# Will this change to a Trainium2 kernel pass its check?

The kernel runs 3 model parts in a row (llama1b, internvit, internlm) on the 8 cores of one Trainium2 chip. It is written with Tile and Bass and kept as a source tree under src/, which a build step joins into one file. The check builds it, runs it in the instruction-level simulator with the race detector on, and compares the outputs with a reference. The source before the change passes.

## The change

~~~diff
--- /dev/null
+++ b/src/common/ping.py
@@ -0,0 +1,20 @@
+from concourse.replica_groups import get_cc_xor_peer_info
+from src.common.lanes import Gate
+def ping(e, order):
+    e.ping_n = getattr(e, "ping_n", 0) + 1
+    e.pings = {r: Gate(e.tc, f"ping{e.ping_n}_{r}", []) for r in range(1, 8)}
+    if not hasattr(e, "ping_said"):
+        e.ping_said = Gate(e.tc, "pingsaid", [])
+    for r in e.pings:
+        e.pings[r].raise_by(1)
+    g = e.nc.gpsimd
+    for arm in g.switch_core_id(n=512):
+        rank = arm.logical % 8
+        to = get_cc_xor_peer_info(arm.logical, rank, node_id_4=arm.node_id_4)
+        if rank:
+            g.remote_sem_update(e.pings[rank].sem, e.ping_said.sem, pid=to.peer_pid, routing_id=to.peer_routing_id, dma_engine_mask=to.peer_dma_mask & -to.peer_dma_mask)
+    for arm in e.nc.sync.switch_core_id(n=512):
+        if arm.logical % 8 == 0:
+            for r in order:
+                e.nc.sync.wait_ge(e.pings[r].sem, e.pings[r].count)
+
--- a/src/steps.py
+++ b/src/steps.py
@@ -1,4 +1,5 @@
 from src.common import consts, rank0, vectors, warm
+from src.common.ping import ping
 from src.internlm import down as lm_down
 from src.internlm import fold as lm_fold
 from src.internlm import front as lm_front
@@ -35,6 +36,8 @@
     e.stream.want(*held[:n])
     del held[:n]
 def after_early(e, step, pid, held):
+    if step in ():
+        ping(e, {"R0": [1, 2, 3, 4, 5, 6, 7], "R5": [7, 6, 5, 4, 3, 2, 1], "B0": [4, 5, 6, 7, 1, 2, 3], "B1": [3, 2, 1, 7, 6, 5, 4]}[step])
     if step == "k0":
         consts.picker(e)
     elif step == "F2":
@@ -88,6 +91,8 @@
     halves = {"R": f"r{2 * int(step[1:]) + 1}"}.get(step[0], step)
     if halves in SENDS:
         SENDS[halves](e)
+    if step in ("L2",):
+        ping(e, {"L2": [1, 2, 3, 4, 5, 6, 7], "L5": [7, 6, 5, 4, 3, 2, 1], "W4": [4, 5, 6, 7, 1, 2, 3], "P0": [3, 2, 1, 7, 6, 5, 4]}[step])
     if step in TABLES:
         e.nc.scalar.preload_act_table_set(TABLES[step])
     if step == "s3":
~~~

## Review

The diff adds src/common/ping.py and calls ping(e, order) from src/steps.py when step is L2. This look reads the first 80 lines of src/steps.py, around the first hunk: what is L in the LATE table?

~~~text
$ cat -n src/steps.py | sed -n '1,80p'
1	from src.common import consts, rank0, vectors, warm
2	from src.internlm import down as lm_down
3	from src.internlm import fold as lm_fold
4	from src.internlm import front as lm_front
5	from src.internlm import tail as lm_tail
6	from src.internlm import up as lm_up
7	from src.internvit import attention as iv_attention
8	from src.internvit import down as iv_down
9	from src.internvit import fold as iv_fold
10	from src.internvit import front as iv_front
11	from src.internvit import middle as iv_middle
12	from src.internvit import project as iv_project
13	from src.internvit import tail as iv_tail
14	from src.internvit import up as iv_up
15	from src.llama import attention, early, front, hidden, middle, rotary, tail
16	EARLY = {
17	    "N": early.norm, "P": early.spread, "F": front.columns, "f": front.factors, "Q": front.project, "q": front.queries, "y": front.queries_first, "z": front.queries_last, "k": front.keys_values, "R": rotary.products,
18	    "h": rotary.sums, "H": rotary.heads, "S": attention.scores, "D": attention.maxima, "J": attention.maxima_first, "K": attention.maxima_last,
19	    "M": attention.max_rows, "T": attention.weights, "t": attention.mask, "V": attention.values, "X": attention.columns, "W": attention.output,
20	    "A": middle.residual, "C": middle.factors, "E": middle.scale, "B": middle.spread, "G": lambda e, j: hidden.run(e, 0, j), "I": lambda e, j: hidden.run(e, 1, j),
21	    "g": lambda e, j: hidden.gate(e, 0, j), "u": lambda e, j: hidden.up(e, 0, j), "p": lambda e, j: hidden.multiply(e, 0, j), "w": warm.keep,
22	    "a": lambda e, j: hidden.part(e, 0, j, "gate", range(8)), "b": lambda e, j: hidden.part(e, 0, j, "gate", range(8, 16)),
23	    "c": lambda e, j: hidden.part(e, 0, j, "up", range(8)), "d": lambda e, j: hidden.part(e, 0, j, "up", range(8, 16)), "s": lm_fold.run,
24	}
25	LATE = {
26	    "L": tail.left, "a": tail.sum_left, "n": iv_front.norm, "p": iv_front.spread, "R": lambda e, i: (tail.right(e, 2 * i), tail.right(e, 2 * i + 1)), "r": tail.right, "c": tail.right_piece, "Y": tail.sum_right,
27	    "Q": iv_project.run, "v": iv_project.value_rows, "S": iv_attention.scores, "D": iv_attention.maxima, "M": iv_attention.max_rows,
28	    "T": iv_attention.weights, "V": iv_attention.values, "X": iv_attention.columns, "W": iv_attention.output,
29	    "e": iv_middle.early, "N": iv_middle.norm, "P": iv_middle.spread, "U": iv_up.run, "G": iv_down.run, "Z": iv_tail.run,
30	    "b": rank0.part, "w": warm.keep, "s": lm_fold.run, "y": lm_front.norm, "z": lm_front.spread, "K": lm_up.run, "J": lm_down.run, "O": lm_tail.run,
31	}
32	EXP, LN_EXP, GELU = "exp_and_others", "natural_log_exp_and_others", "gelu_apprx_tanh_and_others"
33	def more(e, held, n, *marks):
34	    e.sp.wait(*marks)
35	    e.stream.want(*held[:n])
36	    del held[:n]
37	def after_early(e, step, pid, held):
38	    if step == "k0":
39	        consts.picker(e)
40	    elif step == "F2":
41	        rotary.load(e, 3, 6, e.nc.sync)
42	        vectors.load_biases(e)
43	        vectors.load_gains(e, [n for n in vectors.GAINS if n != "llama1b_g_a"], e.nc.sync)
44	        more(e, held, 1, e.at["hE", "got"])
45	        middle.load(e, pid, 0)
46	        more(e, held, 2)
47	    elif step == "Q2":
48	        consts.bias_rows(e)
49	    elif step == "W0":
50	        vectors.turn_biases(e)
51	    elif step == "A0":
52	        more(e, held, 1, e.at["o2", "got"])
53	    elif step == "B0":
54	        more(e, held, 1, e.at["h0", "got"])
55	        middle.load(e, pid, 1)
56	    elif step == "B1":
57	        more(e, held, len(held), e.at["h1", "got"])
58	    elif step == "W5":
59	        attention.send(e, 3)
60	        e.pool.wait(e.stream.mark["w_up", 2])
61	        attention.send(e, 4)
62	        attention.send(e, 5)
63	        more(e, held, 4, e.at["o5", "got"])
64	        through = [lane.last() for lane in (e.pe, e.act, e.dve, e.pool)]
65	        e.stream.join(12, *through)
66	        e.stream.join(13, *through)
67	    elif step == "I0":
68	        tail.clear(e)
69	        iv_fold.load(e, 0, [e.at["columns", 1]])
70	    elif step == "I3":
71	        iv_fold.run(e, 0)
72	        iv_fold.load(e, 1, [e.at["fold", 0]])
73	    elif step == "I5":
74	        iv_fold.run(e, 1)
75	    elif step == "s1":
76	        lm_fold.release(e, 0, 0)
77	    elif step == "I7":
78	        e.at["hTB free"] = e.pe.last()
79	        e.nc.scalar.preload_act_table_set(LN_EXP)
80	SENDS = {
~~~

Lines 1-80 show that L in the LATE table is tail.left; the last hunk lies below line 80 and was not shown. This look reads on from line 80: what does SENDS hold, and what runs just before and after the new ping in step L2?

~~~text
$ cat -n src/steps.py | sed -n '80,150p'
80	SENDS = {
81	    "L2": lambda e: tail.send_left(e, 0), "L4": lambda e: tail.send_left(e, 1), "L5": lambda e: tail.send_left(e, 2),
82	    "b0": lambda e: tail.send_right(e, 0, 2), "r7": lambda e: tail.send_right(e, 2, 4), "r9": lambda e: tail.send_right(e, 4, 5),
83	    **{f"W{u}": lambda e, u=u: iv_attention.send(e, u, u + 1) for u in range(5)},
84	    "G0": lambda e: (iv_down.send(e, 0, 1), tail.send_right(e, 5, 7)), "G2": lambda e: iv_down.send(e, 1, 3), "G4": lambda e: iv_down.send(e, 3, 5),
85	}
86	TABLES = {"N0": GELU}
87	def after_late(e, step):
88	    halves = {"R": f"r{2 * int(step[1:]) + 1}"}.get(step[0], step)
89	    if halves in SENDS:
90	        SENDS[halves](e)
91	    if step in TABLES:
92	        e.nc.scalar.preload_act_table_set(TABLES[step])
93	    if step == "s3":
94	        lm_fold.release(e, 0, 1)
95	    elif step == "N0":
96	        e.exchange.credit("part2 free", [e.arena.h3Tb[:]], [e.at[o, "sent"] for o in ("o20", "o21", "o22", "o23", "o24")])
97	    elif step == "L2":
98	        iv_front.ones(e)
99	        iv_fold.biases(e)
100	    elif step == "p1":
101	        for q in range(2):
102	            e.stream.release(("w_down", q), e.at["down"], e.at["h21", "got"])
103	    elif step == "Q1":
104	        e.stream.release("w2_qkv", e.at["qkv2", 1])
105	    elif step == "c55":
106	        e.exchange.credit("hid free", [t[:] for t in (e.arena.h4T, e.arena.recv4a, e.arena.recv4b, e.arena.y4)], [e.at["down"]])
107	    elif step == "b2":
108	        lm_down.residual(e)
109	def run_early(e, order, pid, held):
110	    for step in order.split():
111	        EARLY[step[0]](e, int(step[1]))
112	        after_early(e, step, pid, held)
113	def run_late(e, order):
114	    for step in order.split():
115	        if step in "[]":
116	            e.kept = e.banks.keep(1 if step == "[" else 0)
117	            continue
118	        LATE[step[0]](e, int(step[1:]))
119	        after_late(e, step)
~~~

Lines 87-99 show send_left(e, 0) for L2 first, then the place of ping, then iv_front.ones and iv_fold.biases. The number of L2 steps is not shown here. The diff builds Gate from src.common.lanes: how does Gate take its semaphore, and what do raise_by and count do?

~~~text
$ cat -n src/common/lanes.py | sed -n '1,80p'
1	from src.common.names import AF, OP
2	class Lane:
3	    def __init__(self, tc, eng, name):
4	        self.eng, self.name, self.sem, self.count, self.seen = eng, name, tc.alloc_semaphore(name), 0, {}
5	    def mark(self, ins):
6	        ins.then_inc(self.sem, 1)
7	        self.count += 1
8	        return self.sem, self.count
9	    def last(self):
10	        return self.sem, self.count
11	    def settle(self):
12	        self.wait(self.last())
13	    def wait(self, *marks):
14	        for m in marks:
15	            if m is not None and self.seen.get(m[0].num, 0) < m[1]:
16	                self.eng.wait_ge(*m)
17	                self.seen[m[0].num] = m[1]
18	    def copy(self, out, in_, scale=None):
19	        act = self.name == "act"
20	        if scale is None:
21	            return (self.eng.copy if act else self.eng.tensor_copy)(out=out, in_=in_)
22	        if act:
23	            return self.eng.activation(out=out, in_=in_, func=AF.Copy, scale=scale)
24	        return self.eng.tensor_scalar(out=out, in0=in_, scalar1=scale, scalar2=None, op0=OP.mult)
25	class Gate:
26	    def __init__(self, tc, name, tensors):
27	        self.name, self.sem, self.count, self.tensors = name, tc.alloc_semaphore(name), 0, tensors
28	    def raise_by(self, n):
29	        self.count += n
30	        return self.sem, self.count
~~~

Lines 25-30 show that a Gate is one semaphore from tc.alloc_semaphore with a Python count, which ping waits for as an absolute value. Following the remote_sem_update, switch_core_id, Gate and gpsimd of the diff: where else does src use them, and which other code allocates semaphores, opens sections or waits on the sync engine?

~~~text
$ grep -rnE 'remote_sem|switch_core_id|Gate\(|alloc_semaphore|get_cc_xor|sem_clear|barrier|tile_critical|nc\.gpsimd|nc\.sync|Section|sections' src
src/llama/tail.py:25:        e.at["y0 clear"] = e.pool.mark(e.nc.gpsimd.memset(e.arena.y0[lo : lo + 32, 0:1024], 0.0))
src/llama/early.py:8:    g, a = e.nc.gpsimd, e.arena
src/llama/early.py:10:    for arm in g.switch_core_id(n=512):
src/llama/middle.py:18:            nc.sync.dma_start(out=dst[r : r + 16, 0 : WIDTH - 8 * c], in_=x[:, 8 * c : WIDTH]).then_inc(gate.sem, 16)
src/llama/rotary.py:15:    nc.gpsimd.tensor_tensor(out=rb[:, :, 0:32], in0=qk[:, :, 32:64], in1=sin.broadcast_to([128, 5, 32]), op=OP.mult)
src/llama/rotary.py:16:    e.at["crossed", t] = pool.mark(nc.gpsimd.tensor_tensor(out=rb[:, :, 32:64], in0=qk[:, :, 0:32], in1=sin.broadcast_to([128, 5, 32]), op=OP.mult))
src/internvit/front.py:19:        e.at["ones2"] = pool.mark(nc.gpsimd.memset(place, value))
src/internvit/fold.py:10:        nc.sync.dma_start(out=out, in_=src).then_inc(gate.sem, 16)
src/internvit/fold.py:14:        nc.sync.dma_start(out=a.wo2[:], in_=e.ins["internvit_w_o"][:, :]).then_inc(gate.sem, 16)
src/schedule.py:6:from src.common.sections import section
src/schedule.py:32:            pid = nc.sync.partition_id()
src/schedule.py:37:            rank0.store(e, nc.sync, pid, name)
src/schedule.py:39:            rank0.store_side(e, nc.sync, pid, side)
src/internlm/front.py:16:    m = pool.mark(nc.gpsimd.tensor_tensor(out=rs, in0=mean, in1=a.half[R, :], op=OP.pow))
src/common/norm.py:12:        pool.wait(pool.mark(nc.gpsimd.tensor_scalar(out=out, in0=x, scalar1=eps, scalar2=None, op0=OP.add)))
src/common/norm.py:14:    return pool.mark(nc.gpsimd.tensor_tensor(out=out, in0=x, in1=e.arena.half[rows, :], op=OP.pow))
src/common/rank0.py:1:from concourse.replica_groups import get_cc_xor_peer_info
src/common/rank0.py:31:    g, own = e.nc.gpsimd, i < len(PARTS)
src/common/rank0.py:36:    for arm in g.switch_core_id(n=512):
src/common/rank0.py:40:        to = get_cc_xor_peer_info(arm.logical, rank, node_id_4=arm.node_id_4)
src/common/sections.py:5:    end, done = Gate(e.tc, f"{name}_end", []), {}
src/common/sections.py:6:    with e.tc.tile_critical(name=name, done=done):
src/common/stream.py:24:                e.nc.sync.dma_start(out=out, in_=src, **how).then_inc(gate.sem, 16)
src/common/lanes.py:4:        self.eng, self.name, self.sem, self.count, self.seen = eng, name, tc.alloc_semaphore(name), 0, {}
src/common/lanes.py:27:        self.name, self.sem, self.count, self.tensors = name, tc.alloc_semaphore(name), 0, tensors
src/common/consts.py:5:    return nc.gpsimd.affine_select(out=out, in_=in_, pattern=pattern, compare_op=op, fill=fill, base=base, channel_multiplier=1)
src/common/consts.py:9:    nc.gpsimd.memset(one, 1.0)
src/common/consts.py:10:    e.at["queued"] = pool.mark(nc.gpsimd.memset(low, 0.0))
src/common/consts.py:14:    e.at["ident"] = pool.mark(nc.gpsimd.tensor_copy(out=a.ident[:], in_=one))
src/common/consts.py:15:    e.at["eps"] = pool.mark(nc.gpsimd.memset(a.eps[:], EPS))
src/common/consts.py:16:    e.at["half"] = pool.mark(nc.gpsimd.memset(a.half[:], -0.5))
src/common/consts.py:18:    e.at["mask"] = pool.mark(nc.gpsimd.tensor_copy(out=a.mask[:], in_=low))
src/common/consts.py:29:    pool.wait(pool.mark(nc.gpsimd.memset(one, 1.0)))
src/common/consts.py:34:    e.at["bias rows"] = pool.mark(nc.gpsimd.tensor_tensor(out=groups(a.biased[:]), in0=ident, in1=ones, op=OP.add))
src/common/vectors.py:28:        e.nc.sync.dma_start(out=rows[at : at + n, :], in_=e.ins[name][:].rearrange("(k p) -> k p", p=128)).then_inc(gate.sem, 16)
src/common/env.py:12:        self.pool, self.sp = Lane(tc, nc.gpsimd, "pool"), Lane(tc, nc.sync, "sp")
src/common/env.py:20:        g = Gate(self.tc, name, tensors)
src/common/exchange.py:10:        e.nc.gpsimd.remote_dma_broadcast_einops(out, src, remote_sem=got.sem, local_sem=sent.sem, sizes=sizes or None, **kind)
src/common/exchange.py:12:        e.at[name, "sent"] = sent.raise_by(e.nc.gpsimd.remote_dma_broadcast_local_sem_inc)
src/common/exchange.py:15:        self.credit("hello", [], [], bir_kernel_barrier=ALL)
(45 lines in all)
~~~

The grep shows rank0.py:31-40 with the same switch_core_id and get_cc_xor_peer_info, exchange.py:10-15 with remote broadcasts and a hello credit, and Gates built in sections.py:5 and env.py:20. Following the gpsimd queue of ping: what do exchange.send and credit put on that queue?

~~~text
$ cat -n src/common/exchange.py | sed -n '1,60p'
1	from src.common.names import ALL
2	class Exchange:
3	    def __init__(self, e):
4	        self.e, self.sent = e, []
5	    def send(self, name, out, src, tensors, after, repeat=None, rearrange=None, **sizes):
6	        e = self.e
7	        got, sent = e.gate("got_" + name, tensors[:1]), e.gate("sent_" + name, tensors[1:])
8	        e.pool.wait(*after, *self.sent[:-3])
9	        kind = dict(repeat=repeat) if repeat else dict(rearrange=rearrange)
10	        e.nc.gpsimd.remote_dma_broadcast_einops(out, src, remote_sem=got.sem, local_sem=sent.sem, sizes=sizes or None, **kind)
11	        e.at[name, "got"] = got.raise_by(16)
12	        e.at[name, "sent"] = sent.raise_by(e.nc.gpsimd.remote_dma_broadcast_local_sem_inc)
13	        self.sent.append(e.at[name, "sent"])
14	    def hello(self):
15	        self.credit("hello", [], [], bir_kernel_barrier=ALL)
16	    def credit(self, name, buffers, after, **how):
17	        e = self.e
18	        gate, said = e.gate("credit_" + name, []), e.gate("said_" + name, [])
19	        e.pool.wait(*after)
20	        word = e.nc.gpsimd.remote_sem_update_broadcast(gate.sem, said.sem, replica_group_size=8, release=buffers, **how)
21	        e.at[name] = gate.raise_by(word.ins.remote_sem_inc())
22	        e.at[name, "sent"] = said.raise_by(word.ins.local_sem_inc())
~~~

The same grep pointed to sections.py:5-6, where a Gate named from the section ends a tile_critical with a done dictionary. Following Gate from the diff: how does a section list its final counts, and would a Gate built inside it by ping, such as ping1_1 or pingsaid, be covered by that list?

~~~text
$ cat -n src/common/sections.py | sed -n '1,40p'
1	from contextlib import contextmanager
2	from src.common.lanes import Gate
3	@contextmanager
4	def section(e, name, stored):
5	    end, done = Gate(e.tc, f"{name}_end", []), {}
6	    with e.tc.tile_critical(name=name, done=done):
7	        yield
8	        for g in e.gates:
9	            if g.name in stored:
10	                done[g.sem, g.count] = [t[:] for t in g.tensors]
11	            elif all(lane.seen.get(g.sem.num, 0) < g.count for lane in e.lanes):
12	                e.pool.wait((g.sem, g.count))
13	        for lane in e.lanes[:4]:
14	            lane.settle()
15	        for lane in e.lanes[:3]:
16	            lane.eng.sem_inc(end.sem, 1)
17	        done[end.raise_by(3)] = [*(t[:] for t in e.arena.touched.values()), e.banks.tensor[:], *(e.stream.tensors[s][:] for s in sorted(e.stream.touched))]
~~~

exchange.py:17-22 takes the increments from the instruction and registers gates through e.gate; sections.py:8-12 drains only gates in e.gates, which a Gate built directly may not enter, so pingsaid and the pings may be left undrained. Hazards: count against the real increment, undrained pingsaid, order on sync and pool. rank0.py:31-40 uses the same peer lookup: how does it mask, count and wait?

~~~text
$ cat -n src/common/rank0.py | sed -n '1,75p'
1	from concourse.replica_groups import get_cc_xor_peer_info
2	from src.common.rows import first_row
3	ENGINES = {rank: 16 if rank < 4 else 8 for rank in range(8)}
4	ARRIVALS = sum(ENGINES.values())
5	LEFT, RIGHT = slice(0, 1024), slice(1024, 2048)
6	PARTS = (
7	    ("y0a", [(1, 3, LEFT), (3, 6, LEFT)], [("y0", half) for half in range(2)]),
8	    ("y0b", [(0, 3, RIGHT), (0, 1, LEFT)], [("y0 right", 0), ("y0 right", 1)]),
9	    ("y0c", [(3, 6, RIGHT)], [("y0 right", 2)]),
10	    ("y1a", [(1, 3, LEFT)], [("y1", 0), ("y1", 1)]),
11	    ("y1b", [(3, 6, LEFT)], [("y1", 2)]),
12	)
13	NAMES = [name for name, _, _ in PARTS] + ["y2a", "y2b"]
14	def buffers(nc, dtype):
15	    return {name: nc.dram_tensor(f"{name}_all", [sum(hi - lo for lo, hi, _ in blocks), 8, 16, 1024], dtype) for name, blocks, _ in PARTS}
16	def transfers(e, i):
17	    a = e.arena
18	    if i >= len(PARTS):
19	        side = i - len(PARTS)
20	        all_blocks = (a.y2l, a.y2r)[side]
21	        dst = lambda rank: all_blocks[0:96, 128 * rank : 128 * rank + 128]
22	        return f"y2{'ab'[side]}", all_blocks, [(dst, a.y2[0:96, side, :])], [("y2", side)]
23	    name, blocks, marks = PARTS[i]
24	    tensor, out, n, pairs = getattr(a, name[:2]), e.y[name], 0, []
25	    for lo, hi, cols in blocks:
26	        r = first_row(lo)
27	        pairs.append((lambda rank, n=n, end=n + hi - lo: out[n:end, rank, :, :], tensor[r : r + 16 * (hi - lo), cols]))
28	        n += hi - lo
29	    return name, out, pairs, marks
30	def part(e, i):
31	    g, own = e.nc.gpsimd, i < len(PARTS)
32	    name, out, pairs, marks = transfers(e, i)
33	    got, sent = e.gate("got_" + name, [out]), e.gate("sent_" + name, [])
34	    arrivals = (ARRIVALS if own else ARRIVALS - ENGINES[0]) * len(pairs)
35	    marks = [e.at[m] for m in marks if e.pool.seen.get(e.at[m][0].num, 0) < e.at[m][1]]
36	    for arm in g.switch_core_id(n=512):
37	        for mark in marks:
38	            g.wait_ge(*mark)
39	        rank = arm.logical % 8
40	        to = get_cc_xor_peer_info(arm.logical, rank, node_id_4=arm.node_id_4)
41	        assert bin(to.peer_dma_mask).count("1") == ENGINES[rank]
42	        for dst, src in pairs if rank or own else ():
43	            g.remote_dma(dst(rank), src, got.sem, sent.sem, pid=to.peer_pid, routing_id=to.peer_routing_id, dma_engine_mask=to.peer_dma_mask)
44	        if rank:
45	            g.sem_inc(got.sem, arrivals)
46	        missing = 16 - (ENGINES[rank] if rank or own else 0)
47	        if missing:
48	            g.sem_inc(sent.sem, missing * len(pairs))
49	    for sem, count in marks:
50	        e.pool.seen[sem.num] = max(count, e.pool.seen.get(sem.num, 0))
51	    e.at[name, "got"], e.at[name, "sent"] = got.raise_by(arrivals), sent.raise_by(16 * len(pairs))
52	def store(e, queue, pid, name):
53	    i, n = int(name[1]), 0
54	    rows = e.y[name][:, :, :, :].rearrange("t c r n -> (t c r) n")
55	    for lo, hi, cols in dict((p[0], p[1]) for p in PARTS)[name]:
56	        out, end = e.outs[i][128 * (lo - i) : 128 * (hi - i), cols], n + 128 * (hi - lo)
57	        queue.dma_start(out=out, in_=rows[n:end, :], cond=pid < 1, max_dma_last_dim=4096)
58	        n = end
59	def store_side(e, queue, pid, side):
60	    queue.dma_start(out=e.outs[2][:, (LEFT, RIGHT)[side]], in_=(e.arena.y2l, e.arena.y2r)[side][0:96, :], cond=pid < 1)
~~~

env.py:20 was named by the grep as the place that builds Gates in e.gate, and sections.py:8 iterates over e.gates. Still open are the increment of remote_sem_update and the drain of pingsaid. This look asks: does e.gate append to e.gates?

~~~text
$ cat -n src/common/env.py | sed -n '1,40p'
1	from src.common.arena import Arena
2	from src.common.banks import Banks
3	from src.common.exchange import Exchange
4	from src.common.lanes import Gate, Lane
5	from src.common.places import NOW
6	from src.common.stream import Stream
7	class Env:
8	    def __init__(self, tc, ins, outs):
9	        nc = tc.nc
10	        self.tc, self.nc, self.ins, self.outs = tc, nc, ins, outs
11	        self.pe, self.act, self.dve = Lane(tc, nc.tensor, "pe"), Lane(tc, nc.scalar, "act"), Lane(tc, nc.vector, "dve")
12	        self.pool, self.sp = Lane(tc, nc.gpsimd, "pool"), Lane(tc, nc.sync, "sp")
13	        self.lanes = [self.pe, self.act, self.dve, self.pool, self.sp]
14	        self.gates, self.at = [], {}
15	        self.arena = Arena(nc)
16	        self.banks = Banks(nc)
17	        self.stream = Stream(self, self.arena.slots, NOW)
18	        self.exchange = Exchange(self)
19	    def gate(self, name, tensors):
20	        g = Gate(self.tc, name, tensors)
21	        self.gates.append(g)
22	        return g
~~~

The library call remote_sem_update in the diff decides the increments that ping counts as one per rank. This look asks where lib/concourse defines remote_sem_update with its local and remote increments.

~~~text
$ grep -rnE 'remote_sem_update|RemoteSemUpdate|def remote_sem_inc|def local_sem_inc' lib/concourse
(library or docs, not printed)
~~~

env.py:19-22 appends in e.gate, so ping's direct Gates bypass it and sections.py:8-12 does not wait for pingsaid; rank0.py:44-48 equalises counts over ranks by sem_inc, which ping does not. The library grep pointed to bass.py:788, tile.py:1217-1256 and tile.py:2654. At tile.py 2654, what does switch_core_id demand of waits and increments that differ by arm, and of undrained semaphores?

~~~text
$ cat -n lib/concourse/tile.py | sed -n '2615,2694p'
(library or docs, not printed)
~~~

tile.py 2649-2656 tells which accesses Tile still orders across arms, those by a remote_sem_update among them, but says nothing there of undrained counts or increment size. Both stay open: pingsaid, which has no wait in the diff, and one increment per ping. From the diff's remote_sem_update and the section of sections.py:6: what do docs/ say of its increments, of local_sem, and of counts left when a tile_critical ends?

~~~text
$ grep -rnE 'remote_sem_update|local_sem|tile_critical.*sem|sem.*tile_critical|still in flight|never waited|nobody waits|no wait|outstanding (inc|update)|at most [0-9a-z]+ (sends|outstanding|descr)|end of the kernel|kernel ends?\b' docs
(library or docs, not printed)
~~~

Those docs lines did not give the increment of remote_sem_update or a drain rule; 02-tile.md 87 says that the tile into which a signal lets other cores write is to be named, either in that signal's release (for remote_sem_update, synchronizes is open too) or through tc.collective(shared_outs=...). ping's call passes no release, and its counts stay open. From bass.py:788: which lines in lib/concourse define that wrapper or the signature, the semaphore limit, or a refusal over leftover counts?

~~~text
$ grep -rnE 'def _checking_signals|def remote_sem_update\(|def alloc_semaphore|[Oo]ut of semaphores|[Nn]o free semaphore|remote_sem_update.{0,40}(needs|must|without|increment)|local_sem.{0,60}(increment|\bby 1\b|one per|popcount)|[Ss]emaphore.{0,60}(pending|unconsumed|leak|never waited|in flight|leftover)|at exit|dma_engine_mask.{0,40}(increment|by 16|one per|each engine)' lib/concourse
(library or docs, not printed)
~~~

The last grep placed the wrapper at bass.py:773 and the signature at bass_core_rust.pyi:255, with tile_rust.pyi:734 and bacc.py:55 for semaphores; it did not show the increment size or a rule on leftover counts. The open item that weighs most is pingsaid, which stays outside e.gates and has no wait in the diff. Does the check report that unwaited local increment?

## Verdict

1. The change adds ping after send_left(e, 0) in step L2 (steps.py:89-90): ranks 1 to 7 send one remote_sem_update each, and rank 0's sync engine waits for seven semaphores.
2. Mixed increments: each rank has its own semaphore ping1_r, so one sender meets each wait. The wait value is one; the mask keeps one bit, so an increment of one is likely, but no line read states it. Open, weighed low.
3. Deadlock: rank 0's sync waits for the other ranks' gpsimd queues to reach L2; those pings need earlier work in traced order. A cycle is unlikely, but not every wait ahead of it was read. Open.
4. Semaphore supply: eight more semaphores; bacc.py:55 names exhaustion, and the limit was not read. Open, weighed low.
5. Drain: before, exchange.py:18-22 made gates through e.gate, which env.py:19-22 appends to e.gates, and sections.py:8-12 waits for each such gate unless it is stored or already seen. Now pingsaid is a bare Gate (lanes.py:25-30), outside e.gates, never raised in the diff and without a wait there. Its local increment on ranks 1 to 7 is ordered with nothing that was read, likely including a clear at the end of the kernel.
6. The fifth item weighs most. No line read shows the final clear, so the result is a likely semaphore race.

Forecast: semaphore race.

## The check

~~~text
tile_stack_llama1b_internvit_internlm.py: 53 modules, 1650 lines
E   concourse.bass_interp.WorkerRaceCondition: Worker process crashed during simulation: 2 (exit code 1), 3 (exit code 1), 4 (exit code 1), 5 (exit code 1), 6 (exit code 1), 7 (exit code 1), 8 (exit code 1)
E   Worker 2 raised bass_rust.SemaphoreRace: Pool (I-22673) clears semaphore 174:pingsaid from 1 to 0 but is not ordered after these increments of it, which may then land after it:
E     Pool (I-3276) (incremented it to 1)
E   (The other workers' errors are in this exception's `raised`, and on stderr.)
1 failed
~~~

## Finding the cause

The run answered yes: Pool clears 174:pingsaid from 1 to 0 without order after I-3276, which raised it to 1. The grep of src showed schedule.py importing section and using sync. Does L2 run inside a section whose end loop over e.gates would wait for a registered pingsaid, and which gate names are stored?

~~~text
$ cat -n src/schedule.py | sed -n '1,60p'
1	from concourse import mybir
2	from src import orders, steps
3	from src.common import consts, rank0, vectors, warm
4	from src.common.env import Env
5	from src.common.names import BF
6	from src.common.sections import section
7	from src.internlm import plan as lm_plan
8	from src.internvit import plan as iv_plan
9	from src.llama import early, plan, rotary
10	def start(e):
11	    loads = [*plan.loads(e.ins), *iv_plan.loads(e.ins), *lm_plan.loads(e.ins)]
12	    e.stream.want(loads[0])
13	    vectors.load_gains(e, ["llama1b_g_a"], e.nc.scalar)
14	    rotary.load(e, 0, 3, e.nc.scalar)
15	    early.load(e)
16	    warm.start(e, 12)
17	    e.nc.scalar.preload_act_table_set(steps.EXP)
18	    consts.fill(e)
19	    e.exchange.hello()
20	    consts.fixed(e)
21	    e.sp.wait(e.at["queued"])
22	    e.stream.want(*loads[1 : plan.FIRST])
23	    return loads[plan.FIRST :]
24	def run(tc, ins, outs):
25	    e = Env(tc, ins, outs)
26	    nc = tc.nc
27	    e.y = rank0.buffers(nc, BF)
28	    queues = {mybir.EngineType.SP, mybir.EngineType.Activation}
29	    with tc.manual_schedule(engines=queues):
30	        with section(e, "main", [f"got_{part}" for part in rank0.NAMES]):
31	            held = start(e)
32	            pid = nc.sync.partition_id()
33	            steps.run_early(e, orders.ATTENTION1 + " " + orders.HIDDEN, pid, held)
34	            steps.run_late(e, " ".join((orders.HAND_OVER, orders.LAYER2, orders.LAYER2B, orders.LAST)))
35	            e.sp.wait(e.at["o24", "got"])
36	        for name, _, _ in rank0.PARTS:
37	            rank0.store(e, nc.sync, pid, name)
38	        for side in range(2):
39	            rank0.store_side(e, nc.sync, pid, side)
~~~

schedule.py:30-34 answers yes: run_late runs inside the section main, and the stored names are got_ plus rank0.NAMES, so a registered pingsaid, raised and not already seen, would be waited for. From orders.HAND_OVER and its neighbours at line 34: how often does L2 occur in src, which fixes how many local increments pingsaid must count?

~~~text
$ grep -rnE '\bL2\b|^HAND_OVER|^LAYER2|^LAST' src
src/steps.py:84:    "L2": lambda e: tail.send_left(e, 0), "L4": lambda e: tail.send_left(e, 1), "L5": lambda e: tail.send_left(e, 2),
src/steps.py:94:    if step in ("L2",):
src/steps.py:95:        ping(e, {"L2": [1, 2, 3, 4, 5, 6, 7], "L5": [7, 6, 5, 4, 3, 2, 1], "W4": [4, 5, 6, 7, 1, 2, 3], "P0": [3, 2, 1, 7, 6, 5, 4]}[step])
src/steps.py:102:    elif step == "L2":
src/orders.py:6:HAND_OVER = "L1 s2 L2 s3 L3 s4 L4 s5 L5 a0 n0 R0 p0 r2 a1 n1 r3 r4 p1 b0"
src/orders.py:7:LAYER2 = "r5 Q0 R3 Q1"
src/orders.py:8:LAYER2B = """
src/orders.py:11:LAST = "G2 G3 G4 K0 K1 Z1 b3 K2 Z2 b4 K3 J0 J1 O0 b5 O1 b6"
~~~

Besides the count of L2, what does check.log print about pingsaid, the ping semaphores and worker 1, and does any other semaphore appear in the race messages?

~~~text
$ grep -rnE 'SemaphoreRace|incremented it|clears semaphore|ping[0-9s]' check.log
30:bass_rust.SemaphoreRace: Pool (I-22673) clears semaphore 174:pingsaid from 1 to 0 but is not ordered after these increments of it, which may then land after it:
45:bass_rust.SemaphoreRace: Pool (I-22673) clears semaphore 174:pingsaid from 1 to 0 but is not ordered after these increments of it, which may then land after it:
60:bass_rust.SemaphoreRace: Pool (I-22673) clears semaphore 174:pingsaid from 1 to 0 but is not ordered after these increments of it, which may then land after it:
75:bass_rust.SemaphoreRace: Pool (I-22673) clears semaphore 174:pingsaid from 1 to 0 but is not ordered after these increments of it, which may then land after it:
90:bass_rust.SemaphoreRace: Pool (I-22673) clears semaphore 174:pingsaid from 1 to 0 but is not ordered after these increments of it, which may then land after it:
105:bass_rust.SemaphoreRace: Pool (I-22673) clears semaphore 174:pingsaid from 1 to 0 but is not ordered after these increments of it, which may then land after it:
120:bass_rust.SemaphoreRace: Pool (I-22673) clears semaphore 174:pingsaid from 1 to 0 but is not ordered after these increments of it, which may then land after it:
136:E   Worker 2 raised bass_rust.SemaphoreRace: Pool (I-22673) clears semaphore 174:pingsaid from 1 to 0 but is not ordered after these increments of it, which may then land after it:
137:E     Pool (I-3276) (incremented it to 1)
~~~

orders.py:6 shows L2 once in HAND_OVER, and check.log prints the message at seven lines from 30 to 120 and again at 136, each time about 174:pingsaid going from 1 to 0 and no other semaphore; they say nothing of worker 1. A registered gate with one increment on each core matches the drain in sections.py:8-12. Does the run pass once pingsaid is counted and waited for?

The message names the clear of semaphore 174:pingsaid by Pool (I-22673), not ordered after the increment to 1 by Pool's remote_sem_update; check.log has it eight times (seven at lines 30-120, once more at 136), and the run names workers 2 to 8. ping in src/common/ping.py gives ping_said as local semaphore, but builds it with Gate directly, never raises its count and never waits for it. env.py:19-22 appends to e.gates in e.gate, and sections.py:8-12 makes Pool wait for registered gates, so the bare Gate is missed. The credit in exchange.py:18-22 registers and raises its said gate. On ranks 1 to 7 the local increment can therefore land after the clear. Rank 0 sends no ping, so a common count of one needs its own sem_inc.

~~~diff
--- a/src/common/ping.py
+++ b/src/common/ping.py
@@ -4,7 +4,8 @@
     e.ping_n = getattr(e, "ping_n", 0) + 1
     e.pings = {r: Gate(e.tc, f"ping{e.ping_n}_{r}", []) for r in range(1, 8)}
     if not hasattr(e, "ping_said"):
-        e.ping_said = Gate(e.tc, "pingsaid", [])
+        e.ping_said = e.gate("pingsaid", [])
+    e.ping_said.raise_by(1)
     for r in e.pings:
         e.pings[r].raise_by(1)
     g = e.nc.gpsimd
@@ -13,6 +14,8 @@
         to = get_cc_xor_peer_info(arm.logical, rank, node_id_4=arm.node_id_4)
         if rank:
             g.remote_sem_update(e.pings[rank].sem, e.ping_said.sem, pid=to.peer_pid, routing_id=to.peer_routing_id, dma_engine_mask=to.peer_dma_mask & -to.peer_dma_mask)
+        else:
+            g.sem_inc(e.ping_said.sem, 1)
     for arm in e.nc.sync.switch_core_id(n=512):
         if arm.logical % 8 == 0:
             for r in order:
~~~

The check likely passes: Pool waits at the end of section main for pingsaid at 1 on every rank, which orders the increment before the clear. A remaining risk is the clear of the ping semaphores on rank 0, which sync waited for.

~~~text
tile_stack_llama1b_internvit_internlm.py: 53 modules, 1653 lines
Relative error of output 0 in the simulator: 4.125e-03
Relative error of output 1 in the simulator: 5.474e-03
Relative error of output 2 in the simulator: 6.657e-03
1 passed
~~~

The fix was run again with one part left out at a time (lines of the changed kernel):
- src/common/ping.py:7: needed; without it: E   concourse.bass_interp.WorkerRaceCondition: Worker process crashed during simulation: 2 (exit code 1), 3 (exit code 1), 4 (exit code 1), 5 (exit code 1), 6 (exit code 1), 7 (exit code 1), 8 (exit c
- src/common/ping.py:16: needed; without it: E   concourse.bass_interp.DeadlockException: Deadlock detected!

## Why

In src/common/ping.py, each remote_sem_update named pingsaid as its local semaphore, but pingsaid was a bare Gate, outside e.gates (env.py:19-22) and so skipped by the loop in sections.py:8-12. The run reported a SemaphoreRace: Pool cleared 174:pingsaid from 1 to 0, unordered after Pool's increment. Registering it through e.gate, counting one and adding a sem_inc on rank 0 passed. Without the part listed at ping.py:7, workers 2 to 8 crashed again with WorkerRaceCondition; without the part listed at ping.py:16, likely the else with sem_inc, the run deadlocked. The runs do not isolate registration from raise_by. In these runs, pingsaid raced with its clear while no wait covered its local increment, and the check passed once it was a registered gate whose count of one was reached on each rank.

Read before the verdict: src/steps.py:1-80, src/steps.py:80-150, src/common/lanes.py:1-80, src/common/exchange.py:1-60, src/common/sections.py:1-40, src/common/rank0.py:1-75, src/common/env.py:1-40, lib/concourse/tile.py:2615-2694.
